# Will this change to a Trainium2 kernel pass its check?

The kernel runs 3 model parts in a row (pythia1b, helium, granmoe) on the 8 cores of one Trainium2 chip. It is written with Tile and Bass and kept as a source tree under src/, which a build step joins into one file. The check builds it, runs it in the instruction-level simulator with the race detector on, and compares the outputs with a reference. The source before the change passes.

## The change

~~~diff
--- a/src/common/order.py
+++ b/src/common/order.py
@@ -10,10 +10,14 @@
         inst.then_inc(self.sem, by)
         self.n += by
         return self, self.n
+def flat(marks):
+    for mark in marks:
+        if isinstance(mark, list):
+            yield from flat(mark)
+        elif mark is not None:
+            yield mark
 def wait(engine, *marks):
-    for mark in marks:
-        if mark is None:
-            continue
+    for mark in flat(marks):
         count, value = mark
         if value > count.entry and value > count.seen.get(engine, 0):
             engine.wait_ge(count.sem, value - count.entry)
@@ -39,8 +43,9 @@
     def __exit__(self, *exc):
         if exc[0] is None:
             for bank in self.banks.values():
-                if bank.free is not None and bank.free[1] > bank.free[0].entry:
-                    self.frees(bank.free, bank.tensor)
+                for mark in flat([bank.free]):
+                    if mark[1] > mark[0].entry:
+                        self.frees(mark, bank.tensor)
             for count, value, t in self.last.values():
                 self.done.setdefault((count.sem, value - count.entry), []).append(t[:])
             for count in self.k.counts:
--- a/src/common/rows.py
+++ b/src/common/rows.py
@@ -10,12 +10,17 @@
     there = evacuate.copy(k, nc.vector, bank, done, out, src)
     s.frees(done, *(own[j] for j in which))
     s.frees(there, rows)
-def send(k, dst, src, cols=slice(0, 256)):
-    k.x.send_home(dst[:, :, :, :], lambda r: [(dst[:, t, r, cols], src[:, t, 0, cols]) for t in range(2)])
+def send(k, dst, src):
+    k.x.send_home(dst[:, :, :, :], lambda r: [(dst[:, t, r, :], src[:, t, 0, :]) for t in range(2)])
 def send_tiles(k, rows):
     k.x.send_home(rows[:], lambda r: [(rows[:, t, j, r], rows[:, t, j, 0]) for t in range(2) for j in range(2)])
 def store(k, engines, stores):
     for _ in k.x.at_home(*engines):
         for queue, rows, out in stores:
-            queue.dma_start(out=out.rearrange("(t p) n -> p t n", p=Q), in_=rows)
+            if len(rows.shape) == 3 and len(out.shape) == 2:
+                out = out.rearrange("(t p) n -> p t n", p=Q)
+            queue.dma_start(out=out, in_=rows)
+def halves(queues, tensors, out):
+    tiles = out.rearrange("(t p) (r j f) -> t p r j f", p=Q, j=2, f=P)
+    return [(queues[t], rows[:, t], tiles[t, :, :, j]) for j, rows in enumerate(tensors) for t in range(2)]
 
--- a/src/granmoe/keys.py
+++ b/src/granmoe/keys.py
@@ -13,10 +13,10 @@
     there = evacuate.copy(k, nc.scalar if i % 2 else nc.vector, bank, done, p.kt[:, i, 0:320], bank.f[:, 0:320])
     s.frees(done, *p.keys)
     s.frees(there, p.kt)
+    return there
 def pad(k, s):
     t = k.gr.keys[2]
     s.frees(k.pool.up(k.nc.gpsimd.memset(t[64:128], 0.0)), t)
 def pairs(k, s, which):
-    for i in which:
-        pair(k, s, i)
+    return [pair(k, s, i) for i in which]
 
--- a/src/granmoe/norm.py
+++ b/src/granmoe/norm.py
@@ -1,26 +1,12 @@
 from src.common import rms, setup
 from src.common.names import ACT, ALU
-from src.common.order import wait
 from src.granmoe.config import EPS, K, ROWS
-from src.helium.config import LAST
 def rows(k, s):
-    nc, p, he = k.nc, k.gr, k.he
+    nc, p = k.nc, k.gr
     nc.scalar.preload_act_table(ACT.Sqrt)
-    bank = k.banks.next(s)
-    wait(nc.tensor, bank.free)
-    out = bank.f[:, 0:K * ROWS]
-    for r in range(8):
-        nc.tensor.matmul(out, lhsT=k.use(k.ident)[:], rhs=he.last_recv[:, r, :, :], start=r == 0, stop=False, skip_group_check=True)
-    for j in range(2):
-        inst = nc.tensor.matmul(out.rearrange("p (r j t) -> p r j t", r=4, j=2)[:, :, j, :], lhsT=k.ident[:], rhs=k.py.y[j][:, 0:4, LAST], start=False, stop=j == 1, skip_group_check=True)
-    done = k.pe.up(inst)
-    wait(nc.vector, done)
-    bank.free = there = k.dve.up(nc.vector.tensor_copy(out=p.y1[:], in_=out))
-    wait(nc.scalar, there)
     squared = k.act.up(nc.scalar.activation(out=p.sq[:], in_=p.y1[:], func=ACT.Square))
     gain = setup.columns(k, "granmoe_g_a", K).unsqueeze(2).to_broadcast([128, K, ROWS])
-    h = k.dve.up(nc.vector.tensor_tensor(out=p.h[:], in0=p.y1[:], in1=gain, op=ALU.mult), after=there)
-    s.frees(done, he.last_recv, *k.py.y)
+    h = k.dve.up(nc.vector.tensor_tensor(out=p.h[:], in0=p.y1[:], in1=gain, op=ALU.mult))
     s.frees(h, p.y1, p.h)
     s.frees(squared, p.y1)
     return h, squared
--- a/src/granmoe/plan.py
+++ b/src/granmoe/plan.py
@@ -13,7 +13,7 @@
         self.keys = [a("hm", 3072 * j, f"g_keys{j}", [P, 24, 64], BF, (8, 9)) for j in range(3)]
         self.v = [a("att", 5376 + 3072 * j, f"g_v{j}", [P, 24, 64], BF, (5, 10)) for j in range(3)]
         self.kt = a("early", 0, "g_kt", [P, PAIRS, KEYS], BF, (9, 10))
-        self.y1 = a("early", 14336, "g_y1", [P, K, ROWS], BF, (10, 11))
+        self.y1 = a("small", 0, "g_y1", [P, K, ROWS], BF, (0, 11))
         self.sq = a("early", 14720, "g_sq", [P, K, ROWS], BF, (10, 10))
         self.h = a("early", 15104, "g_h", [P, K, ROWS], BF, (10, 10))
         self.root = a("early", 15488, "g_root", [P, ROWS], F32, (10, 10))
--- a/src/granmoe/project.py
+++ b/src/granmoe/project.py
@@ -37,7 +37,7 @@
         src = bank.f[r, 2 * ROWS:3 * ROWS].rearrange("p (b d) -> p b d", d=2)[:, :, d]
         marks.append(count.up(copy(out=p.kt[r, :, 320], in_=src)))
         s.frees(marks[-1], p.qb, p.kt)
-    bank.free = marks[1]
+    bank.free = marks
     s.frees(done, p.rot, p.qkv)
     s.frees(vdone, p.qkv)
     s.frees(vbank.free, p.vn)
--- a/src/granmoe/scores.py
+++ b/src/granmoe/scores.py
@@ -1,10 +1,15 @@
-from src.common import matmul, softmax
+from src.common import softmax
+from src.common.order import wait
 from src.granmoe.config import KEYS, PAIRS
-def emit(k, s, *marks):
-    p = k.gr
+def emit(k, s, marks):
+    nc, p = k.nc, k.gr
     bank = k.banks.next(s)
     out = bank.f[0:48, 0:KEYS]
-    done = matmul.group(k, bank, out, [(p.qb[:, 48 * i:48 * i + 48], p.kt[:, i, :]) for i in range(PAIRS)], *marks)
+    wait(nc.tensor, bank.free)
+    for i in range(PAIRS):
+        wait(nc.tensor, marks[i])
+        inst = nc.tensor.matmul(out, lhsT=p.qb[:, 48 * i:48 * i + 48], rhs=p.kt[:, i, :], start=i == 0, stop=i == PAIRS - 1)
+    done = k.pe.up(inst)
     there = softmax.rows(k, bank, done, out, p.p[:], p.soft)
     s.frees(done, p.qb, p.kt)
     s.frees(there, p.p, p.soft)
--- a/src/helium/down.py
+++ b/src/helium/down.py
@@ -1,17 +1,14 @@
-from src.common import evacuate, matmul
+from src.common import matmul
 from src.common.names import ALU, P
 from src.common.order import wait
-from src.helium.config import FF, LAST, ROWS
+from src.helium.config import FF, ROWS
 def tile(k, s, d):
     nc, p = k.nc, k.he
     bank = k.banks.next(s)
     pairs = [(p.w_down[f // 2][0:n, f % 2, d * P:(d + 1) * P], p.hid[f][0:n]) for f, n in enumerate(FF)]
-    done = ready = matmul.group(k, bank, bank.f[:, 0:ROWS], pairs)
-    if d < 8:
-        ready = evacuate.copy(k, nc.scalar, bank, done, p.last[:, d, :], bank.f[:, LAST])
-        s.frees(ready, p.last)
+    done = matmul.group(k, bank, bank.f[:, 0:ROWS], pairs)
     row, part = k.py.y[d % 2], p.part[d // 8]
-    wait(nc.vector, ready)
+    wait(nc.vector, done)
     bank.free = k.dve.up(nc.vector.scalar_tensor_tensor(out=part[:, d % 8, :], in0=row[:, d // 2, :], scalar=0.125, in1=bank.f[:, 0:ROWS], op0=ALU.mult, op1=ALU.add))
     s.frees(bank.free, part, row)
     return done
--- a/src/helium/plan.py
+++ b/src/helium/plan.py
@@ -18,8 +18,6 @@
         self.hid = [a("hid", 384 * f, f"h_hid{f}", [P, ROWS], BF, (8, 9)) for f in range(len(FF))]
         self.part = [a("part", 6144 + 3072 * j, f"h_part{j}", [P, 8, ROWS], BF, (9, 10)) for j in range(2)]
         self.recv = [a("late", 3072 * j, f"h_recv{j}", [P, 8, ROWS], BF, (9, 11)) for j in range(2)]
-        self.last = a("small", 11520, "last_part", [P, 8, 24], BF, (9, 10))
-        self.last_recv = a("small", 0, "last_recv", [P, 8, 8, 24], BF, (0, 10))
         self.own = [a("small", 7680 + 384 * j, f"h_own{j}", [P, ROWS], BF, (10, 11)) for j in range(2)]
         self.rows = a("mlp", 8192, "h_rows", [96, 2, 2, 8, P], BF, (10, 11))
 
--- a/src/pythia1b/plan.py
+++ b/src/pythia1b/plan.py
@@ -36,6 +36,6 @@
         self.y = [a("late", 6144 + 3072 * j, f"y{j}", [P, 8, HALF], BF, (0, 10)) for j in range(2)]
         self.own = [[a("small", 6144 + 768 * (1 - h) + 384 * j, f"own{h}{j}", [P, HALF], BF, (5, 11)) for j in range(2)] for h in range(2)]
         self.acc = a("small", 9472, "acc", [P, HALF], F32, (6, 6))
-        self.rows = [a("mlp", 16384, "rows0", [Q, 2, 8, 256], BF, (10, 11)), a("small", 8448, "rows1", [Q, 2, 1, 256], BF, (6, 11))]
+        self.rows = [[a("mlp", 16384 + 4096 * j, f"rows0{j}", [Q, 2, 8, P], BF, (10, 11)) for j in range(2)], a("small", 8448, "rows1", [Q, 2, 1, 256], BF, (6, 11))]
         self.late_rows = k.nc.dram_tensor("late_rows", [Q, 2, 8, 256], BF)
 
--- a/src/schedule.py
+++ b/src/schedule.py
@@ -7,6 +7,7 @@
 from src.granmoe import rotation, scores as granmoe_scores
 from src.granmoe.plan import Plan as GranmoePlan
 from src.helium import down as helium_down, fold as helium_fold, gate, load as helium_load, norm as helium_norm
+from src.helium.config import LAST
 from src.helium.plan import Plan as HeliumPlan
 from src.pythia1b import down, fold, load, mix, norm, project, scores, tables, up
 from src.pythia1b.config import EARLY, LATE
@@ -16,7 +17,7 @@
     k = Kernel(tc, ins, outs)
     setup.place(k)
     k.py, k.he, k.gr = PythiaPlan(k), HeliumPlan(k), GranmoePlan(k)
-    targets = [*k.py.recv[LATE], *k.py.recv[EARLY], *k.py.y, k.he.last_recv, *k.he.recv, k.gr.recv, k.he.rows, k.py.rows[EARLY]]
+    targets = [*k.py.recv[LATE], *k.py.recv[EARLY], *k.py.y, k.gr.y1, *k.he.recv, k.gr.recv, k.he.rows, *k.py.rows[EARLY]]
     with tc.manual_schedule():
         k.nc.gpsimd.memset(k.gr.recv[:], 0.0)
         k.x = Exchange(k, [t[:] for t in targets] + [k.py.late_rows[:, :, :, :]], 17)
@@ -104,7 +105,6 @@
     with Section(k) as s:
         down.tiles(k, s, EARLY, EVEN[5:6])
         helium_down.tiles(k, s, range(8))
-    k.x.send(k.he.last_recv[:], k.he.last[:], repeat="R p d t -> S p R d t")
     k.x.scatter_parts(k.he.recv[0][:], k.he.part[0][:])
     with Section(k) as s:
         helium_down.tiles(k, s, range(8, 16))
@@ -113,50 +113,49 @@
 def granmoe(k):
     p, he = k.py, k.he
     with Section(k) as s:
-        down.tiles(k, s, EARLY, EVEN[6:])
+        down.tiles(k, s, EARLY, EVEN[6:7])
+        helium_fold.tile(k, s, 0)
+        down.tiles(k, s, EARLY, EVEN[7:])
+    k.x.send(k.gr.y1[:], he.own[0][:, LAST], repeat="R p t -> S p R t")
+    k.x.scatter_parts(p.recv[EARLY][0][:], p.part[EARLY][0][:])
     out = k.outs[0]
     rows.store(k, [ENG.SP], [(k.nc.sync, p.rows[LATE][:, :, 0], out[192:384, 0:256]),
                             (k.nc.sync, p.late_rows[:, :, 1:8].rearrange("p t r f -> p t (r f)"), out[192:384, 256:])])
     with Section(k) as s:
-        helium_fold.arrived(k, s)
-    k.x.scatter_parts(p.recv[EARLY][0][:], p.part[EARLY][0][:])
-    with Section(k) as s:
-        keys.pairs(k, s, range(12))
-        down.tiles(k, s, EARLY, ODD[:5])
-        folded = [helium_fold.tile(k, s, j) for j in range(2)]
+        down.tiles(k, s, EARLY, ODD[:4])
         h, squared = granmoe_norm.rows(k, s)
-        down.tiles(k, s, EARLY, ODD[5:6])
         root = granmoe_norm.root(k, s, squared)
         there = granmoe_project.emit(k, s, h, root)
-        rows.turn(k, s, he.own, (0, 1), he.rows, he.rows[:, :, :, 0], *folded)
-        down.tiles(k, s, EARLY, ODD[6:7])
+        down.tiles(k, s, EARLY, ODD[4:5])
+        new, _ = granmoe_project.turn(k, s, there)
+        down.tiles(k, s, EARLY, ODD[5:])
+        helium_fold.arrived(k, s)
+    k.x.scatter_parts(p.recv[EARLY][1][:], p.part[EARLY][1][:])
+    with Section(k) as s:
+        turned = keys.pairs(k, s, range(12))
+        there = granmoe_scores.emit(k, s, turned)
+        folded = helium_fold.tile(k, s, 1)
+        rows.turn(k, s, he.own, (0, 1), he.rows, he.rows[:, :, :, 0], folded)
     rows.send_tiles(k, he.rows)
     with Section(k) as s:
-        new, _ = granmoe_project.turn(k, s, there)
-        down.tiles(k, s, EARLY, ODD[7:8])
-    k.x.scatter_parts(p.recv[EARLY][1][:], p.part[EARLY][1][:])
-    with Section(k) as s:
-        there = granmoe_scores.emit(k, s)
         folded = fold.tile(k, s, EARLY, 0)
-        warm.fill(k, s, 10)
         there = granmoe_mix.turn(k, s, there)
-        rows.turn(k, s, p.own[EARLY], (0,), p.rows[EARLY], p.rows[EARLY][:, :, 0, 0:128], folded)
-    rows.send(k, p.rows[EARLY], p.rows[EARLY], slice(0, 128))
+        rows.turn(k, s, p.own[EARLY], (0,), p.rows[EARLY][0], p.rows[EARLY][0][:, :, 0], folded)
+    rows.send(k, p.rows[EARLY][0], p.rows[EARLY][0])
     with Section(k) as s:
         there = granmoe_mix.values(k, s, there, new)
-        warm.fill(k, s, 5)
+        folded = fold.tile(k, s, EARLY, 1)
         output.project(k, s, there)
     output.send(k)
+    with Section(k) as s:
+        rows.turn(k, s, p.own[EARLY], (1,), p.rows[EARLY][1], p.rows[EARLY][1][:, :, 0], folded)
+    rows.send(k, p.rows[EARLY][1], p.rows[EARLY][1])
 def ends(k):
     p = k.py
     with Section(k) as s:
-        folded = fold.tile(k, s, EARLY, 1)
-        rows.turn(k, s, p.own[EARLY], (1,), p.rows[EARLY], p.rows[EARLY][:, :, 0, 128:256], folded)
-    rows.send(k, p.rows[EARLY], p.rows[EARLY], slice(128, 256))
-    with Section(k) as s:
-        warm.fill(k, s, 16)
+        warm.fill(k, s, 24)
         output.finish(k, s)
     k.nc.scalar.dma_start(out=k.outs[2][:, :], in_=k.gr.rows[:])
     rows.store(k, [ENG.SP], [(k.nc.sync, k.he.rows[:].rearrange("p t j r f -> p t (j r f)"), k.outs[1][:, :]),
-                            (k.nc.sync, p.rows[EARLY][:].rearrange("p t r f -> p t (r f)"), k.outs[0][0:192, :])])
+                            *rows.halves([k.nc.sync] * 2, p.rows[EARLY], k.outs[0][0:192, :])])
 
~~~

## Review

The diff reorders the granmoe and ends functions of src/schedule.py, moves g_y1 to the "small" region and lets bank.free hold a list. Starting from the schedule hunks: in what order do the sends, sections and tile users stand in the old src/schedule.py around lines 85 to 165?

~~~text
$ cat -n src/schedule.py | sed -n '84,163p'
84	    rows.send(k, p.late_rows, p.rows[LATE])
85	def helium(k):
86	    with Section(k) as s:
87	        k.nc.scalar.preload_act_table(ACT.Sqrt)
88	        gains = helium_norm.gains(k, s)
89	        down.tiles(k, s, EARLY, EVEN[:5], k.nc.scalar)
90	        total = helium_norm.squares(k, s)
91	        first = [gate.first_products(k, s, gains), *(gate.products(k, s, f) for f in (1, 2))]
92	        root = helium_norm.root(k, s, total)
93	        for f, made in enumerate(first):
94	            gate.finish(k, s, f, *made, root)
95	        gate.tiles(k, s, (3,), root)
96	    with Section(k) as s:
97	        gate.tiles(k, s, (4, 5, 6), root)
98	        keys.pad(k, s)
99	        k.stream.run(s, helium_load.down(k))
100	        k.stream.run(s, granmoe_load.output(k))
101	        k.stream.run(s, granmoe_load.cache(k, "k"))
102	        k.stream.run(s, granmoe_load.projections(k))
103	        k.stream.run(s, granmoe_load.cache(k, "v"))
104	    with Section(k) as s:
105	        down.tiles(k, s, EARLY, EVEN[5:6])
106	        helium_down.tiles(k, s, range(8))
107	    k.x.send(k.he.last_recv[:], k.he.last[:], repeat="R p d t -> S p R d t")
108	    k.x.scatter_parts(k.he.recv[0][:], k.he.part[0][:])
109	    with Section(k) as s:
110	        helium_down.tiles(k, s, range(8, 16))
111	        output.zeros(k, s)
112	    k.x.scatter_parts(k.he.recv[1][:], k.he.part[1][:])
113	def granmoe(k):
114	    p, he = k.py, k.he
115	    with Section(k) as s:
116	        down.tiles(k, s, EARLY, EVEN[6:])
117	    out = k.outs[0]
118	    rows.store(k, [ENG.SP], [(k.nc.sync, p.rows[LATE][:, :, 0], out[192:384, 0:256]),
119	                            (k.nc.sync, p.late_rows[:, :, 1:8].rearrange("p t r f -> p t (r f)"), out[192:384, 256:])])
120	    with Section(k) as s:
121	        helium_fold.arrived(k, s)
122	    k.x.scatter_parts(p.recv[EARLY][0][:], p.part[EARLY][0][:])
123	    with Section(k) as s:
124	        keys.pairs(k, s, range(12))
125	        down.tiles(k, s, EARLY, ODD[:5])
126	        folded = [helium_fold.tile(k, s, j) for j in range(2)]
127	        h, squared = granmoe_norm.rows(k, s)
128	        down.tiles(k, s, EARLY, ODD[5:6])
129	        root = granmoe_norm.root(k, s, squared)
130	        there = granmoe_project.emit(k, s, h, root)
131	        rows.turn(k, s, he.own, (0, 1), he.rows, he.rows[:, :, :, 0], *folded)
132	        down.tiles(k, s, EARLY, ODD[6:7])
133	    rows.send_tiles(k, he.rows)
134	    with Section(k) as s:
135	        new, _ = granmoe_project.turn(k, s, there)
136	        down.tiles(k, s, EARLY, ODD[7:8])
137	    k.x.scatter_parts(p.recv[EARLY][1][:], p.part[EARLY][1][:])
138	    with Section(k) as s:
139	        there = granmoe_scores.emit(k, s)
140	        folded = fold.tile(k, s, EARLY, 0)
141	        warm.fill(k, s, 10)
142	        there = granmoe_mix.turn(k, s, there)
143	        rows.turn(k, s, p.own[EARLY], (0,), p.rows[EARLY], p.rows[EARLY][:, :, 0, 0:128], folded)
144	    rows.send(k, p.rows[EARLY], p.rows[EARLY], slice(0, 128))
145	    with Section(k) as s:
146	        there = granmoe_mix.values(k, s, there, new)
147	        warm.fill(k, s, 5)
148	        output.project(k, s, there)
149	    output.send(k)
150	def ends(k):
151	    p = k.py
152	    with Section(k) as s:
153	        folded = fold.tile(k, s, EARLY, 1)
154	        rows.turn(k, s, p.own[EARLY], (1,), p.rows[EARLY], p.rows[EARLY][:, :, 0, 128:256], folded)
155	    rows.send(k, p.rows[EARLY], p.rows[EARLY], slice(128, 256))
156	    with Section(k) as s:
157	        warm.fill(k, s, 16)
158	        output.finish(k, s)
159	    k.nc.scalar.dma_start(out=k.outs[2][:, :], in_=k.gr.rows[:])
160	    rows.store(k, [ENG.SP], [(k.nc.sync, k.he.rows[:].rearrange("p t j r f -> p t (j r f)"), k.outs[1][:, :]),
161	                            (k.nc.sync, p.rows[EARLY][:].rearrange("p t r f -> p t (r f)"), k.outs[0][0:192, :])])
~~~

The old schedule showed helium_fold.arrived between the row store and the EARLY scatter, after both he.recv scatters; now helium_fold.tile 0 runs in the section before it. Following k.py, k.he and k.gr plans from the diff: which tiles does the whole tree declare by region and offset, and where is Exchange defined?

~~~text
$ grep -rnE 'a\("(small|early|mlp|late)"|class Exchange|def (arrived|scatter_parts|send|send_home|at_home|repeat)\b' src
src/common/rows.py:13:def send(k, dst, src, cols=slice(0, 256)):
src/common/exchange.py:6:class Exchange:
src/common/exchange.py:14:    def send(self, dst, src, **pattern):
src/common/exchange.py:19:    def scatter_parts(self, dst, src):
src/common/exchange.py:23:    def send_home(self, whole, pairs):
src/common/exchange.py:36:    def at_home(self, *engines):
src/pythia1b/plan.py:6:        self.w_k = a("early", 0, "w_k", [P, K, 256], BF, (0, 2))
src/pythia1b/plan.py:7:        self.w_q = a("early", 8192, "w_q", [P, K, 256], BF, (0, 2))
src/pythia1b/plan.py:8:        self.w_v = a("early", 16384, "w_v", [P, K, 256], BF, (0, 2))
src/pythia1b/plan.py:9:        self.x = [a("early", 24576 + 4096 * i, f"x{i}", [P, 2048], BF, (0, 1)) for i in range(3)]
src/pythia1b/plan.py:10:        self.xt = a("early", 36864, "xt", [P, K, ROWS], BF, (1, 2))
src/pythia1b/plan.py:11:        self.ha = a("early", 49152, "ha", [P, K, ROWS], BF, (1, 2))
src/pythia1b/plan.py:13:        self.w_o = a("mlp", 0, "w_o", [P, 2, 2048], BF, (0, 10))
src/pythia1b/plan.py:14:        self.w_up = [a("mlp", 8192 * (1 + i), f"w_up{i}", [P, 4, 1024], BF, (0, 6)) for i in range(4)]
src/pythia1b/plan.py:15:        self.w_down = [a("mlp", 8192 * (5 + i), f"w_down{i}", [P, 2, 2048], BF, (0, 10)) for i in range(4)]
src/pythia1b/plan.py:34:        self.recv = [None, [a("late", 3072 * j, f"recv1{j}", [P, 8, HALF], BF, (0, 6)) for j in range(2)]]
src/pythia1b/plan.py:36:        self.y = [a("late", 6144 + 3072 * j, f"y{j}", [P, 8, HALF], BF, (0, 10)) for j in range(2)]
src/pythia1b/plan.py:37:        self.own = [[a("small", 6144 + 768 * (1 - h) + 384 * j, f"own{h}{j}", [P, HALF], BF, (5, 11)) for j in range(2)] for h in range(2)]
src/pythia1b/plan.py:38:        self.acc = a("small", 9472, "acc", [P, HALF], F32, (6, 6))
src/pythia1b/plan.py:39:        self.rows = [a("mlp", 16384, "rows0", [Q, 2, 8, 256], BF, (10, 11)), a("small", 8448, "rows1", [Q, 2, 1, 256], BF, (6, 11))]
src/granmoe/output.py:19:def send(k):
src/granmoe/plan.py:12:        self.w_o = a("mlp", 36864, "g_w_o", [P, 2, 1024], BF, (8, 10))
src/granmoe/plan.py:15:        self.kt = a("early", 0, "g_kt", [P, PAIRS, KEYS], BF, (9, 10))
src/granmoe/plan.py:16:        self.y1 = a("early", 14336, "g_y1", [P, K, ROWS], BF, (10, 11))
src/granmoe/plan.py:17:        self.sq = a("early", 14720, "g_sq", [P, K, ROWS], BF, (10, 10))
src/granmoe/plan.py:18:        self.h = a("early", 15104, "g_h", [P, K, ROWS], BF, (10, 10))
src/granmoe/plan.py:19:        self.root = a("early", 15488, "g_root", [P, ROWS], F32, (10, 10))
src/granmoe/plan.py:20:        self.qkv = a("early", 15584, "g_qkv", [P, 2, ROWS], BF, (10, 10))
src/granmoe/plan.py:21:        self.qb = a("early", 15680, "g_qb", [P, PAIRS * 52], BF, (10, 10))
src/granmoe/plan.py:22:        self.vn = a("early", 16928, "g_vn", [ROWS, 64], BF, (10, 10))
src/granmoe/plan.py:23:        self.p = a("early", 17056, "g_p", [48, KEYS], BF, (10, 10))
src/granmoe/plan.py:24:        self.pt = a("early", 17728, "g_pt", [P, 3, 48], BF, (10, 10))
src/granmoe/plan.py:25:        self.mix = a("early", 18016, "g_mix", [P, 2, ROWS], BF, (10, 10))
src/granmoe/plan.py:26:        self.y2 = a("early", 18112, "g_y2", [P, K, ROWS], BF, (11, 11))
src/granmoe/plan.py:27:        self.rows = a("early", 18496, "g_rows", [ROWS, 1024], BF, (11, 11))
src/granmoe/plan.py:28:        self.soft = a("early", 20544, "g_soft", [48, 4], F32, (10, 10))
src/granmoe/plan.py:29:        self.recv = a("small", 3072, "g_recv", [P, 8, 192], BF, (0, 11))
src/helium/plan.py:6:        self.w_gate = [a("early", at, f"w_gate{i}", [P, K, PARTS[i][1]], BF, (3, 8)) for i, at in enumerate((0, 32768))]
src/helium/plan.py:7:        self.w_up = [a("early", at, f"h_w_up{i}", [P, K, PARTS[i][1]], BF, (3, 8)) for i, at in enumerate((16384, 44544))]
src/helium/plan.py:8:        self.w_down = [a("mlp", 8192 * (1 + i), f"h_w_down{i}", [P, 2, 2048], BF, (8, 9)) for i in range(3)]
(53 lines in all)
~~~

The old schedule gave the order of sections; the diff changes wait and the Section exit. In src/common/order.py, how do counts, entry values, seen values and frees act, and would keys.pair in another Section than the reader keep its marks valid?

~~~text
$ cat -n src/common/order.py | sed -n '1,75p'
1	class Count:
2	    def __init__(self, tc, name):
3	        self.name, self.sem = name, tc.alloc_semaphore(name)
4	        self.n = 0
5	        self.entry = 0
6	        self.seen = {}
7	    def up(self, inst, after=None, by=1):
8	        if after is not None and after[1] > after[0].entry:
9	            inst.wait_op(after[0].sem, after[1] - after[0].entry, "sem-ge")
10	        inst.then_inc(self.sem, by)
11	        self.n += by
12	        return self, self.n
13	def wait(engine, *marks):
14	    for mark in marks:
15	        if mark is None:
16	            continue
17	        count, value = mark
18	        if value > count.entry and value > count.seen.get(engine, 0):
19	            engine.wait_ge(count.sem, value - count.entry)
20	            count.seen[engine] = value
21	class Section:
22	    def __init__(self, k):
23	        self.k, self.done, self.last, self.constants = k, {}, {}, {}
24	    def __enter__(self):
25	        for count in self.k.counts:
26	            count.entry = count.n
27	            count.seen = {}
28	        self.guard = self.k.tc.tile_critical(done=self.done)
29	        self.guard.__enter__()
30	        self.banks = {}
31	        self.k.section = self
32	        return self
33	    def frees(self, mark, *tensors):
34	        count, value = mark
35	        assert value > count.entry, "a mark from before this section"
36	        for t in tensors:
37	            before = self.last.get((t.name, count.name))
38	            self.last[t.name, count.name] = (count, max(value, before[1] if before else 0), t)
39	    def __exit__(self, *exc):
40	        if exc[0] is None:
41	            for bank in self.banks.values():
42	                if bank.free is not None and bank.free[1] > bank.free[0].entry:
43	                    self.frees(bank.free, bank.tensor)
44	            for count, value, t in self.last.values():
45	                self.done.setdefault((count.sem, value - count.entry), []).append(t[:])
46	            for count in self.k.counts:
47	                if count.n > count.entry:
48	                    self.done.setdefault((count.sem, count.n - count.entry), [])
49	            if self.done:
50	                self.done[next(iter(self.done))].extend(t[:] for t in self.constants.values())
51	            self.k.section = None
52	        return self.guard.__exit__(*exc)
~~~

The lines of src/common/order.py showed seen is kept per engine, frees per tile and count, and a mark from an earlier Section is skipped by wait. The grep named src/common/exchange.py lines 6 to 36. How do send, scatter_parts, send_home and at_home bind a target index or size to the call order, and what do they order?

~~~text
$ cat -n src/common/exchange.py | sed -n '1,70p'
1	from concourse import bass
2	from concourse.replica_groups import get_cc_xor_peer_info
3	from src.common.names import CORES, ENG
4	ALL = [list(range(CORES))]
5	ARMS = 128
6	class Exchange:
7	    def __init__(self, k, targets, slots):
8	        self.k = k
9	        self.guard = k.tc.collective(replica_groups=ALL, shared_outs=targets, sems=slots)
10	        self.cc = self.guard.__enter__()
11	        self.slot = 0
12	    def close(self):
13	        self.guard.__exit__(None, None, None)
14	    def send(self, dst, src, **pattern):
15	        sem = self.cc.sems[self.slot]
16	        self.slot += 1
17	        inc = self.cc.remote_dma_broadcast_einops(dst, src, remote_sem=sem, **pattern)
18	        self.cc.wait_inc(sem, inc, acquire=[dst])
19	    def scatter_parts(self, dst, src):
20	        self.send(dst, src, rearrange="R p S t -> S p R t")
21	    def gather_tiles(self, dst, src):
22	        self.send(dst, src, repeat="R p t -> S p R t")
23	    def send_home(self, whole, pairs):
24	        sem = self.cc.sems[self.slot]
25	        self.slot += 1
26	        for arm in self.k.tc.SwitchCoreId([ENG.Pool], n=ARMS):
27	            rank = arm.logical % CORES
28	            if rank:
29	                peer = get_cc_xor_peer_info(arm.logical, rank)
30	                to = dict(rid=peer.peer_routing_id, pnc=peer.peer_pid, write_sem=sem.sem)
31	                pieces = [([bass.Src(src)], [bass.Dst(dst, **to)]) for dst, src in pairs(rank)]
32	                self.cc.remote_dma_fused([bass.RemoteDMATransfer(dma_engine_mask=peer.peer_dma_mask, pieces=pieces)])
33	            else:
34	                masks = (get_cc_xor_peer_info(arm.logical + r, r).peer_dma_mask for r in range(1, CORES))
35	                self.cc.wait_inc(sem, sum(mask.bit_count() for mask in masks), acquire=[whole])
36	    def at_home(self, *engines):
37	        for arm in self.k.tc.SwitchCoreId(engines, n=ARMS):
38	            if arm.logical % CORES == 0:
39	                yield
~~~

The diff lets bank.free be a list in project.py and drops the per-tile last copy in down.py. Following the list-valued bank.free of the diff: which lines of src/common build, wait on or index bank.free?

~~~text
$ grep -rnE '\.free\b|vbank|bank = |marks' src
src/common/evacuate.py:6:        bank.free = k.act.up(engine.copy(out=out, in_=in_))
src/common/evacuate.py:8:        bank.free = k.dve.up(engine.tensor_copy(out=out, in_=in_))
src/common/evacuate.py:9:    return bank.free
src/common/evacuate.py:13:        bank.free = k.act.up(engine.activation(out=out, in_=in_, func=ACT.Identity, bias=column, scale=1.0))
src/common/evacuate.py:15:        bank.free = k.dve.up(engine.tensor_scalar_add(out, in_, column))
src/common/evacuate.py:16:    return bank.free
src/common/evacuate.py:24:    bank.free = k.dve.up(inst)
src/common/evacuate.py:25:    return bank.free
src/common/evacuate.py:28:    bank.free = k.dve.up(k.nc.vector.tensor_scalar(out=out, in0=in_, scalar1=column, scalar2=factor, op0=ALU.add, op1=ALU.mult))
src/common/evacuate.py:29:    return bank.free
src/common/transpose.py:2:def into(k, bank, pairs, rows, *marks):
src/common/transpose.py:4:    wait(nc.tensor, bank.free, *marks)
src/common/warm.py:4:    bank = k.banks.next(s)
src/common/warm.py:6:    wait(k.nc.tensor, bank.free)
src/common/warm.py:9:    bank.free = k.pe.up(inst)
src/common/banks.py:7:        self.free = None
src/common/banks.py:13:        bank = self.ring[self.turn % 8]
src/common/order.py:13:def wait(engine, *marks):
src/common/order.py:14:    for mark in marks:
src/common/order.py:42:                if bank.free is not None and bank.free[1] > bank.free[0].entry:
src/common/order.py:43:                    self.frees(bank.free, bank.tensor)
src/common/rows.py:4:def turn(k, s, own, which, rows, out, *marks):
src/common/rows.py:6:    bank = k.banks.next(s)
src/common/rows.py:8:    done = transpose.into(k, bank, pairs, P, *marks)
src/common/rms.py:3:def add_squares(k, out, squares, first, last, *marks):
src/common/rms.py:5:    wait(nc.tensor, *marks)
src/common/rms.py:12:    bank.free = k.act.up(nc.scalar.activation(out=out, in_=sums, func=ACT.Sqrt, bias=eps, scale=1.0 / features))
src/common/rms.py:14:    wait(nc.vector, bank.free)
src/common/vectors.py:25:        bank = k.banks.next(s)
src/common/fold.py:4:def parts(k, bank, out, parts_, *marks):
src/common/fold.py:5:    return matmul.group(k, bank, out, [(k.use(k.ident)[:], part) for part in parts_], *marks)
src/common/matmul.py:2:def group(k, bank, out, pairs, *marks):
src/common/matmul.py:4:    wait(nc.tensor, bank.free, *marks)
src/common/softmax.py:12:    bank.free = k.act.up(nc.scalar.activation(out=out, in_=scores, func=ACT.Exp, bias=stat[:, 0:1], scale=scale, accum_out=stat[:, 1:2]))
src/common/softmax.py:13:    wait(nc.vector, bank.free)
src/pythia1b/down.py:6:    bank = k.banks.next(s)
src/pythia1b/mix.py:6:    bank = k.banks.next(s)
src/pythia1b/mix.py:25:        bank = k.banks.next(s)
src/pythia1b/norm.py:26:    bank = k.banks.next(s)
src/pythia1b/norm.py:31:    s.frees(bank.free, p.xt)
(112 lines in all)
~~~

The diff makes keys.pair return its copy mark and scores.emit wait marks[i] before each matmul. Following that hunk: in src/granmoe/keys.py, which engine copies each pair, and are both columns 0 to 319 and column 320 of kt written before the scores read them?

~~~text
$ cat -n src/granmoe/keys.py | sed -n '1,25p'
1	from src.common import evacuate
2	from src.common.names import P
3	from src.common.order import wait
4	from src.granmoe.config import TILES
5	def pair(k, s, i):
6	    nc, p = k.nc, k.gr
7	    bank = k.banks.next(s)
8	    wait(nc.tensor, bank.free)
9	    for j, n in TILES:
10	        src = p.keys[j][:, 2 * i:2 * i + 2, :].rearrange("p b e -> p (b e)")
11	        inst = nc.tensor.matmul(bank.f[:, P * j:P * j + n], lhsT=src, rhs=k.use(k.ident)[:, 0:n], start=True, stop=True)
12	    done = k.pe.up(inst)
13	    there = evacuate.copy(k, nc.scalar if i % 2 else nc.vector, bank, done, p.kt[:, i, 0:320], bank.f[:, 0:320])
14	    s.frees(done, *p.keys)
15	    s.frees(there, p.kt)
16	def pad(k, s):
17	    t = k.gr.keys[2]
18	    s.frees(k.pool.up(k.nc.gpsimd.memset(t[64:128], 0.0)), t)
19	def pairs(k, s, which):
20	    for i in which:
21	        pair(k, s, i)
~~~

src/common/exchange.py showed each send takes the next slot and announces its arrivals with wait_inc, and no line there shows a remote send asking whether the target is free. The diff moves helium_fold.arrived after the EARLY scatter of part 0. In src/helium/fold.py, what does arrived wait for, and what does tile read and write?

~~~text
$ cat -n src/helium/fold.py | sed -n '1,40p'
1	from src.common import evacuate, fold
2	from src.helium.config import ROWS
3	def arrived(k, s):
4	    p = k.he
5	    s.frees(k.pool.up(k.nc.gpsimd.tensor_copy(out=p.seen[:], in_=p.recv[1][0:1, 0, 0:16])), p.seen, p.recv[1])
6	def tile(k, s, j):
7	    p = k.he
8	    bank = k.banks.next(s)
9	    done = fold.parts(k, bank, bank.f[:, 0:ROWS], [p.recv[j][:, r, :] for r in range(8)])
10	    there = evacuate.copy(k, k.nc.vector, bank, done, p.own[j][:], bank.f[:, 0:ROWS])
11	    s.frees(done, p.recv[j])
12	    s.frees(there, p.own[j])
13	    return there
~~~

Hazards open: remote landing in recv[EARLY] before the peer stops using those bytes; keys read after phase 9; own[0][:, LAST] sent strided; y1 at small 0; list-valued bank.free. Following the plan lines of the diff: where do recv, part, hm, small and att tiles lie, and what are LAST, EARLY and KEYS?

~~~text
$ grep -rnE '^(LAST|EARLY|LATE|KEYS|ROWS|K|EVEN|ODD|PAIRS|EPS|TILES|HALF|Q)\b.*=|a\("(hm|att|part|small|late|hid|ln|mid)"|self\.recv|self\.part|recv\[EARLY\]|recv\[0\]|EARLY, LATE' src
src/schedule.py:12:from src.pythia1b.config import EARLY, LATE
src/schedule.py:14:EVEN, ODD = range(0, 16, 2), range(1, 16, 2)
src/schedule.py:19:    targets = [*k.py.recv[LATE], *k.py.recv[EARLY], *k.py.y, k.he.last_recv, *k.he.recv, k.gr.recv, k.he.rows, k.py.rows[EARLY]]
src/schedule.py:108:    k.x.scatter_parts(k.he.recv[0][:], k.he.part[0][:])
src/schedule.py:122:    k.x.scatter_parts(p.recv[EARLY][0][:], p.part[EARLY][0][:])
src/schedule.py:137:    k.x.scatter_parts(p.recv[EARLY][1][:], p.part[EARLY][1][:])
src/common/setup.py:4:EPS = (1e-6, 1e-5)
src/common/rows.py:3:Q = 96
src/pythia1b/config.py:1:ROWS, K = 384, 16
src/pythia1b/config.py:2:HALF = 192
src/pythia1b/config.py:3:LATE, EARLY = 1, 0
src/pythia1b/config.py:4:Q = 96
src/pythia1b/config.py:5:EPS = 1e-5
src/pythia1b/plan.py:12:        self.hm = a("hm", 0, "hm", [P, K, ROWS], BF, (1, 6))
src/pythia1b/plan.py:16:        self.stats = a("att", 5376, "stats", [P, 3, 4, 6], F32, (1, 1))
src/pythia1b/plan.py:17:        self.mv = a("att", 5664, "mv", [P, 3, 5], F32, (1, 1))
src/pythia1b/plan.py:20:        self.xc = a("att", 2304, "xc", [P, 3, 256], BF, (1, 6))
src/pythia1b/plan.py:21:        self.angles = [a("att", 1536 + 384 * i, f"angles{i}", [P, 3, 64], BF, (0, 1)) for i in range(2)]
src/pythia1b/plan.py:22:        self.xct = a("att", 0, "xct", [P, 2, ROWS], BF, (0, 11))
src/pythia1b/plan.py:23:        self.cos = a("att", 3840, "cos", [64, ROWS], BF, (0, 2))
src/pythia1b/plan.py:24:        self.sin = a("att", 4608, "sin", [64, ROWS], BF, (0, 2))
src/pythia1b/plan.py:25:        self.k = a("att", 5376, "k", [P, 2, ROWS], BF, (2, 4))
src/pythia1b/plan.py:26:        self.q = a("att", 6912, "q", [P, 2, ROWS], BF, (2, 4))
src/pythia1b/plan.py:27:        self.v = a("att", 8448, "v", [P, 3, 256], BF, (2, 4))
src/pythia1b/plan.py:28:        self.turn = a("att", 9984, "turn", [64, 2, ROWS], F32, (2, 2))
src/pythia1b/plan.py:29:        self.p = [a("att", 9984 + 768 * i, f"p{i}", [Q, ROWS], BF, (3, 4)) for i in range(4)]
src/pythia1b/plan.py:30:        self.pt = [a("att", 3840, "pt_early", [P, 2, HALF], BF, (4, 4)), a("att", 13056, "pt_late", [P, 3, HALF], BF, (4, 4))]
src/pythia1b/plan.py:31:        self.mix = [a("att", 1536, "mix_early", [P, 2, HALF], BF, (4, 10)), a("att", 4608, "mix_late", [P, 2, HALF], BF, (4, 5))]
src/pythia1b/plan.py:32:        self.hid = [[a("hid", 3072 * (1 - h) + 384 * f, f"hid{h}{f}", [P, HALF], BF, (4, 5) if h else (6, 10)) for f in range(FF_TILES)] for h in range(2)]
src/pythia1b/plan.py:33:        self.part = [[a("part", 3072 * j, f"part{h}{j}", [P, 8, HALF], BF, (5, 6) if h else (7, 11)) for j in range(2)] for h in range(2)]
src/pythia1b/plan.py:34:        self.recv = [None, [a("late", 3072 * j, f"recv1{j}", [P, 8, HALF], BF, (0, 6)) for j in range(2)]]
src/pythia1b/plan.py:35:        self.recv[0] = [a(*at, f"recv0{j}", [P, 8, HALF], BF, life) for j, (at, life) in enumerate(((("att", 2304), (7, 11)), (("mlp", 24576), (10, 11))))]
src/pythia1b/plan.py:36:        self.y = [a("late", 6144 + 3072 * j, f"y{j}", [P, 8, HALF], BF, (0, 10)) for j in range(2)]
src/pythia1b/plan.py:37:        self.own = [[a("small", 6144 + 768 * (1 - h) + 384 * j, f"own{h}{j}", [P, HALF], BF, (5, 11)) for j in range(2)] for h in range(2)]
src/pythia1b/plan.py:38:        self.acc = a("small", 9472, "acc", [P, HALF], F32, (6, 6))
src/pythia1b/plan.py:39:        self.rows = [a("mlp", 16384, "rows0", [Q, 2, 8, 256], BF, (10, 11)), a("small", 8448, "rows1", [Q, 2, 1, 256], BF, (6, 11))]
src/granmoe/mix.py:5:TILES = [(0, 128), (1, 128), (2, 65)]
src/granmoe/config.py:1:ROWS, K = 24, 8
src/granmoe/config.py:2:PAIRS = 12
src/granmoe/config.py:3:KEYS = 321
(62 lines in all)
~~~

The grep put recv0 part 1 at mlp 24576, the h_w_down[2] bytes, and in the diff arrived precedes that send. Part 0 lies at att 2304 from phase 7. LAST was not among its 40 lines. The diff places project.emit and project.turn in one Section: does src/granmoe/project.py wait within turn for vn, qkv and bank users?

~~~text
$ cat -n src/granmoe/project.py | sed -n '1,65p'
1	from src.common import matmul
2	from src.common.names import ALU
3	from src.common.order import wait
4	from src.granmoe.config import K, ROWS
5	def emit(k, s, h, root):
6	    nc, p = k.nc, k.gr
7	    bank = k.banks.next(s)
8	    for i, w in enumerate((p.w_q, p.w_kv)):
9	        done = matmul.group(k, bank, bank.f[:, ROWS * i:ROWS * (i + 1)], [(w[:, c, :], p.h[:, c, :]) for c in range(K)], h)
10	    wait(nc.vector, done, root)
11	    factors = p.root[:].unsqueeze(1).to_broadcast([128, 2, ROWS])
12	    bank.free = k.dve.up(nc.vector.tensor_tensor(out=p.qkv[:], in0=bank.f[:, 0:2 * ROWS].rearrange("p (i b) -> p i b", i=2), in1=factors, op=ALU.mult))
13	    s.frees(done, p.h, p.w_q, p.w_kv)
14	    s.frees(bank.free, p.root, p.qkv)
15	    return bank.free
16	def turn(k, s, there):
17	    nc, p = k.nc, k.gr
18	    bank = k.banks.next(s)
19	    wait(nc.tensor, bank.free, there)
20	    for g in range(2):
21	        nc.tensor.matmul(bank.f[:, ROWS * g:ROWS * (g + 1)], lhsT=p.rot[:, g, :], rhs=p.qkv[:, 0, :], start=True, stop=True)
22	    done = k.pe.up(nc.tensor.matmul(bank.f[:, 2 * ROWS:3 * ROWS], lhsT=p.rot[0:64, 2, :], rhs=p.qkv[0:64, 1, :], start=True, stop=True))
23	    vbank = k.banks.next(s)
24	    wait(nc.tensor, vbank.free)
25	    vdone = k.pe.up(nc.tensor.transpose(vbank.b[0:ROWS, 0:64], p.qkv[64:128, 1, :], k.use(k.ident)[64:128, 64:128]))
26	    wait(nc.scalar, vdone)
27	    vbank.free = k.act.up(nc.scalar.copy(out=p.vn[:], in_=vbank.b[0:ROWS, 0:64]))
28	    wait(nc.sync, vbank.free)
29	    new = k.stream.load(s, p.v[2], p.v[2][64:65, :, :], p.vn[:])
30	    copies = ((nc.vector, nc.vector.tensor_copy, k.dve), (nc.scalar, nc.scalar.copy, k.act))
31	    marks = []
32	    for d, (engine, copy, count) in enumerate(copies):
33	        r = slice(64 * d, 64 * d + 64)
34	        wait(engine, done, k.mark["qb0"])
35	        src = bank.f[r, 0:2 * ROWS].rearrange("p (g b d) -> p b g d", g=2, d=2)[:, :, :, d]
36	        count.up(copy(out=p.qb[r].rearrange("p (b c) -> p b c", c=52)[:, :, 2 * d:2 * d + 2], in_=src))
37	        src = bank.f[r, 2 * ROWS:3 * ROWS].rearrange("p (b d) -> p b d", d=2)[:, :, d]
38	        marks.append(count.up(copy(out=p.kt[r, :, 320], in_=src)))
39	        s.frees(marks[-1], p.qb, p.kt)
40	    bank.free = marks[1]
41	    s.frees(done, p.rot, p.qkv)
42	    s.frees(vdone, p.qkv)
43	    s.frees(vbank.free, p.vn)
44	    s.frees(new, p.vn)
45	    return new, marks
~~~

Still open: the value of LAST, and who else holds small 0 to 384, small 7680 to 8448 and the hm bytes of g_keys, since earlier lists stopped at 40 lines. Which helium and granmoe lines set those, and does any line place a tile there in a later phase?

~~~text
$ grep -rnE 'a\("(hm|small)"|^LAST|\("small"|\("hm"|LAST\b.*slice|seen =|def a\b|lambda region|k\.at|k\.tile|def place' src
src/common/arena.py:28:    def place(self, region, at, name, shape, dtype, phases):
src/common/order.py:6:        self.seen = {}
src/common/order.py:27:            count.seen = {}
src/common/setup.py:5:def place(k):
src/pythia1b/plan.py:12:        self.hm = a("hm", 0, "hm", [P, K, ROWS], BF, (1, 6))
src/pythia1b/plan.py:37:        self.own = [[a("small", 6144 + 768 * (1 - h) + 384 * j, f"own{h}{j}", [P, HALF], BF, (5, 11)) for j in range(2)] for h in range(2)]
src/pythia1b/plan.py:38:        self.acc = a("small", 9472, "acc", [P, HALF], F32, (6, 6))
src/pythia1b/plan.py:39:        self.rows = [a("mlp", 16384, "rows0", [Q, 2, 8, 256], BF, (10, 11)), a("small", 8448, "rows1", [Q, 2, 1, 256], BF, (6, 11))]
src/granmoe/plan.py:13:        self.keys = [a("hm", 3072 * j, f"g_keys{j}", [P, 24, 64], BF, (8, 9)) for j in range(3)]
src/granmoe/plan.py:29:        self.recv = a("small", 3072, "g_recv", [P, 8, 192], BF, (0, 11))
src/build.py:181:    def place(name):
src/helium/config.py:5:LAST = slice(168, 192)
src/helium/plan.py:13:        self.sq = [a("hm", 9216 + 1536 * i, f"sq{i}", [P, 4, ROWS], BF, (8, 8)) for i in range(2)]
src/helium/plan.py:14:        self.acc = a("small", 9472, "h_acc", [P, 2, ROWS], F32, (8, 8))
src/helium/plan.py:15:        self.sums = a("small", 11008, "h_sums", [P, ROWS], BF, (8, 8))
src/helium/plan.py:16:        self.seen = a("small", 9472, "h_seen", [1, 16], BF, (10, 10))
src/helium/plan.py:21:        self.last = a("small", 11520, "last_part", [P, 8, 24], BF, (9, 10))
src/helium/plan.py:22:        self.last_recv = a("small", 0, "last_recv", [P, 8, 8, 24], BF, (0, 10))
src/helium/plan.py:23:        self.own = [a("small", 7680 + 384 * j, f"h_own{j}", [P, ROWS], BF, (10, 11)) for j in range(2)]
~~~

src/helium/config.py:5 gives LAST as slice(168, 192), contiguous; the small and hm lists show nobody later on those bytes; project.turn waits there on the tensor engine. Open: leftover users of removed names and readers of y1. Which src/ lines still use last_recv, he.last, y1 or rows[EARLY]?

~~~text
$ grep -rnE 'last_recv|he\.last|p\.last|\.y1\b|y1\[|LAST\b|rows\[EARLY\]|rows\.send\(|keys\.pairs?\(|rms\.(root|add|inv|[a-z_]+)\(|evacuate\.copy\(k, nc\.scalar|gather_tiles\(|x\.send\(' src
src/schedule.py:19:    targets = [*k.py.recv[LATE], *k.py.recv[EARLY], *k.py.y, k.he.last_recv, *k.he.recv, k.gr.recv, k.he.rows, k.py.rows[EARLY]]
src/schedule.py:74:    k.x.gather_tiles(p.y[0][:], p.own[LATE][0][:])
src/schedule.py:77:    k.x.gather_tiles(p.y[1][:], p.own[LATE][1][:])
src/schedule.py:84:    rows.send(k, p.late_rows, p.rows[LATE])
src/schedule.py:107:    k.x.send(k.he.last_recv[:], k.he.last[:], repeat="R p d t -> S p R d t")
src/schedule.py:124:        keys.pairs(k, s, range(12))
src/schedule.py:143:        rows.turn(k, s, p.own[EARLY], (0,), p.rows[EARLY], p.rows[EARLY][:, :, 0, 0:128], folded)
src/schedule.py:144:    rows.send(k, p.rows[EARLY], p.rows[EARLY], slice(0, 128))
src/schedule.py:154:        rows.turn(k, s, p.own[EARLY], (1,), p.rows[EARLY], p.rows[EARLY][:, :, 0, 128:256], folded)
src/schedule.py:155:    rows.send(k, p.rows[EARLY], p.rows[EARLY], slice(128, 256))
src/schedule.py:161:                            (k.nc.sync, p.rows[EARLY][:].rearrange("p t r f -> p t (r f)"), k.outs[0][0:192, :])])
src/common/exchange.py:21:    def gather_tiles(self, dst, src):
src/pythia1b/project.py:33:    return done, evacuate.copy(k, nc.scalar, bank, done, p.v[:, i, :], bank.f[:, 0:256])
src/granmoe/norm.py:5:from src.helium.config import LAST
src/granmoe/norm.py:13:        nc.tensor.matmul(out, lhsT=k.use(k.ident)[:], rhs=he.last_recv[:, r, :, :], start=r == 0, stop=False, skip_group_check=True)
src/granmoe/norm.py:15:        inst = nc.tensor.matmul(out.rearrange("p (r j t) -> p r j t", r=4, j=2)[:, :, j, :], lhsT=k.ident[:], rhs=k.py.y[j][:, 0:4, LAST], start=False, stop=j == 1, skip_group_check=True)
src/granmoe/norm.py:18:    bank.free = there = k.dve.up(nc.vector.tensor_copy(out=p.y1[:], in_=out))
src/granmoe/norm.py:20:    squared = k.act.up(nc.scalar.activation(out=p.sq[:], in_=p.y1[:], func=ACT.Square))
src/granmoe/norm.py:22:    h = k.dve.up(nc.vector.tensor_tensor(out=p.h[:], in0=p.y1[:], in1=gain, op=ALU.mult), after=there)
src/granmoe/norm.py:23:    s.frees(done, he.last_recv, *k.py.y)
src/granmoe/norm.py:24:    s.frees(h, p.y1, p.h)
src/granmoe/norm.py:25:    s.frees(squared, p.y1)
src/granmoe/norm.py:30:    summed = rms.add_squares(k, bank.f[:, 0:ROWS], [p.sq[:, c, :] for c in range(K)], True, True, bank.free, squared)
src/granmoe/norm.py:31:    there = rms.inverse_root(k, bank, summed, bank.f[:, 0:ROWS], p.root[:], 128 * K, setup.eps_column(k, EPS), ACT.Exp)
src/granmoe/output.py:28:    bank.free = there = k.dve.up(nc.vector.scalar_tensor_tensor(out=p.y2[:], in0=summed, scalar=RESIDUAL, in1=p.y1[:], op0=ALU.mult, op1=ALU.add))
src/granmoe/output.py:30:    s.frees(there, p.y1, p.y2)
src/granmoe/plan.py:16:        self.y1 = a("early", 14336, "g_y1", [P, K, ROWS], BF, (10, 11))
src/granmoe/keys.py:13:    there = evacuate.copy(k, nc.scalar if i % 2 else nc.vector, bank, done, p.kt[:, i, 0:320], bank.f[:, 0:320])
src/helium/down.py:4:from src.helium.config import FF, LAST, ROWS
src/helium/down.py:11:        ready = evacuate.copy(k, nc.scalar, bank, done, p.last[:, d, :], bank.f[:, LAST])
src/helium/down.py:12:        s.frees(ready, p.last)
src/helium/norm.py:31:    done = rms.add_squares(k, bank.f[:, 0:ROWS], [p.sums[:]], True, True, bank.free, total)
src/helium/norm.py:33:    there = rms.inverse_root(k, bank, done, bank.f[:, 0:ROWS], p.root[:], 128 * K, setup.eps_column(k, EPS), ACT.Silu)
src/helium/config.py:5:LAST = slice(168, 192)
src/helium/plan.py:22:        self.last_recv = a("small", 0, "last_recv", [P, 8, 8, 24], BF, (0, 10))
~~~

The new send has 48 contiguous bytes per partition (24 columns of BF) into y1, where the old one carried eight such groups. Following that call from src/common/exchange.py:17: which lines of the library define the broadcast send and tile_critical, and refuse a shape, alignment or shared_outs tile?

~~~text
$ grep -rnE 'def (remote_dma_broadcast_einops|tile_critical|wait_inc|collective)\b|(assert|raise|if).*(contiguous|DGE|elem_size|align|shared_out|descriptor|acquire|min_bytes|broadcast_einops)' lib/concourse
(library or docs, not printed)
~~~

The last grep over src showed the users of last_recv and he.last are lines the diff removes or rewrites, and output.py:28 reads y1 as before. The bodies of the library's broadcast send and tile_critical were not read; those two stay open. Does the check accept the changed kernel?

## Verdict

1. The change drops last_recv, sends own[0][:, LAST] into y1, defers keys.pairs and arrived, splits rows0 and makes a bank.free a list.
2. Values: each own[0] folds eight parts of 0.125*y plus product, so, rounding apart, its LAST columns are one of the eight tiles of the sum norm.py built before; LAST is slice(168, 192), and R order matches the tile order.
3. y1: small 0 to 384 (8*24*2 bytes) was inside last_recv, and no printed small tile shares it. The local reads rely on the arrivals that exchange.py:18 announces with acquire=[dst]; the body of tile_critical was not read.
4. Peer overwrite: recv0 part 1 (mlp 24576) and both rows0 halves reuse h_w_down bytes. Their sends still follow arrived on Pool, which needs he.recv[1] from the peers. Part 0 lies at att 2304, whose printed earlier tiles end by phase 6; its send follows fold 0.
5. Scores: kt columns 0 to 319 come from vector and scalar copies, and marks[i] is waited before matmul i. Column 320 is written by the same two engines in the prior Section, ahead of those copies.
6. project.turn now shares emit's Section; line 19 waits on there. The list bank.free is handled by wait and Section exit.
7. g_keys has no later hm tenant in the grep. Slots stay balanced: one send replaced by one.
8. Weightiest open risk: the library's limits on the 48-byte send were not read; gather_tiles uses the same pattern, so acceptance is likely.

Forecast: passes.

## The check

~~~text
tile_stack_pythia1b_helium_granmoe.py: 49 modules, 1379 lines
Relative error of output 0 in the simulator: 4.121e-03
Relative error of output 1 in the simulator: 4.930e-03
Relative error of output 2 in the simulator: 5.031e-03
1 passed
~~~

## What the pass rests on

The changed kernel passed with relative errors of 4.1e-03 to 5.0e-03, which answers the question of acceptance, including the 48-byte send. The candidate is the wait on marks[i] in src/granmoe/scores.py, since keys.pairs and the scores now share one Section. Does the kernel fail when that wait alone is gone?

In src/granmoe/scores.py the wait on marks[i] orders each matmul of the tensor engine after the vector or scalar copy that fills p.kt[:, i, 0:320]. Section entry cannot cover this, because copies and matmuls now share a Section. Without it, the wait on bank.free remains, and with a ring of eight banks it leads back to the copy of pair 4; later copies, such as pair 11 on the scalar engine, have no wait before the matmul that reads them. The tensor engine should read kt while it is unwritten or being written.

~~~diff
--- a/src/granmoe/scores.py
+++ b/src/granmoe/scores.py
@@ -7,7 +7,6 @@
     out = bank.f[0:48, 0:KEYS]
     wait(nc.tensor, bank.free)
     for i in range(PAIRS):
-        wait(nc.tensor, marks[i])
         inst = nc.tensor.matmul(out, lhsT=p.qb[:, 48 * i:48 * i + 48], rhs=p.kt[:, i, :], start=i == 0, stop=i == PAIRS - 1)
     done = k.pe.up(inst)
     there = softmax.rows(k, bank, done, out, p.p[:], p.soft)
~~~

The build likely succeeds and the run likely stops on g_kt, either with a RaceCondition between a copy and a score matmul or with the uninitialized read message for g_kt.

~~~text
tile_stack_pythia1b_helium_granmoe.py: 49 modules, 1378 lines
E   concourse.bass_interp.WorkerRaceCondition: Worker process crashed during simulation: 1 (exit code 1), 2 (exit code 1), 3 (exit code 1), 4 (exit code 1), 5 (exit code 1), 6 (exit code 1), 7 (exit code 1), 8 (exit code 1)
E   Worker 1 raised bass_rust.RaceCondition: Single-core race (core 0)
E   READ(timed_kernel/g_kt_224) without proper synchronization with prior op WRITE(timed_kernel/g_kt_224) which is Activation instruction #84, but this READ is only synchronized with Activation instructions through #83.
E   Prior Instruction I-2586 : ACT TensorCopy wait:S[pe]>=120 out=[dt.bfloat16@timed_kernel/g_kt_224_set+1605:[[3852, 128], [1, 320]]] in=[dt.float32@bank7_set:[[512, 128], [1, 320]]]  update:S[act]++1 layer=timed_kernel
E   Current Instruction I-2627 :  PE Matmult out=[dt.float32@bank6_set:[[512, 48], [1, 321]]] in=[dt.bfloat16@timed_kernel/g_kt_224_set+1605:[[3852, 128], [1, 321]], dt.bfloat16@timed_kernel/g_qb_230_set+240:[[624, 128], [1, 48]]] start_tensor_calc=False stop_tensor_calc=False tile_size=(128, 64) tile_position=(0, 0)  layer=timed_kernel
E   Prior WRITE AP: PhysicalAccessPattern(ap=[[3852, 128], [1, 320]], offset=1605, dtype=dt.bfloat16, dynamic_ap_info=None, memref='timed_kernel/g_kt_224', memsetref='timed_kernel/g_kt_224_set', shape_register=None, bass_ap=None)
E   Current READ AP: PhysicalAccessPattern(ap=[[3852, 128], [1, 321]], offset=1605, dtype=dt.bfloat16, dynamic_ap_info=None, memref='timed_kernel/g_kt_224', memsetref='timed_kernel/g_kt_224_set', shape_register=None, bass_ap=None)
E   Shadow view of prior WRITE:1448
E   Shadow view of current READ:1480
E   Prior Instruction Traceback:
E     File "test_sim_stack_pythia1b_helium_granmoe.py", line 1161, in test_tile_stack_pythia1b_helium_granmoe
E       _rtest()
E     File "test_sim_stack_pythia1b_helium_granmoe.py", line 867, in test_tile_stack_pythia1b_helium_granmoe
E       _ret = tile_stack_pythia1b_helium_granmoe_kernel(tc, ins, outs)
E     File "src/main.py:15, in tile_stack_pythia1b_helium_granmoe_kernel
E       schedule__run(tc, ins, outs)
E     File "src/schedule.py:28, in schedule__run
E       schedule__granmoe(k)
E     File "src/schedule.py:135, in schedule__granmoe
E       turned = granmoe_keys__pairs(k, s, range(12))
E     File "src/granmoe/keys.py:21, in granmoe_keys__pairs
E       return [granmoe_keys__pair(k, s, i) for i in which]
E     File "src/granmoe/keys.py:13, in granmoe_keys__pair
E       there = common_evacuate__copy(k, nc.scalar if i % 2 else nc.vector, bank, done, p.kt[:, i, 0:320], bank.f[:, 0:320])
E     File "src/common/evacuate.py:6, in common_evacuate__copy
E       bank.free = k.act.up(engine.copy(out=out, in_=in_))
E   Current Instruction Traceback:
E     File "test_sim_stack_pythia1b_helium_granmoe.py", line 1161, in test_tile_stack_pythia1b_helium_granmoe
E       _rtest()
E     File "test_sim_stack_pythia1b_helium_granmoe.py", line 867, in test_tile_stack_pythia1b_helium_granmoe
E       _ret = tile_stack_pythia1b_helium_granmoe_kernel(tc, ins, outs)
E     File "src/main.py:15, in tile_stack_pythia1b_helium_granmoe_kernel
E       schedule__run(tc, ins, outs)
E     File "src/schedule.py:28, in schedule__run
E       schedule__granmoe(k)
E     File "src/schedule.py:136, in schedule__granmoe
E       there = granmoe_scores__emit(k, s, turned)
E     File "src/granmoe/scores.py:10, in granmoe_scores__emit
E       inst = nc.tensor.matmul(out, lhsT=p.qb[:, 48 * i:48 * i + 48], rhs=p.kt[:, i, :], start=i == 0, stop=i == granmoe_config__PAIRS - 1)
E   caused by RuntimeError: in instruction I-2627: OpDebugInfo(OpDebugInfoData { op_name: None, tensorizer_id: None, filename: Some("tile_stack_pythia1b_helium_granmoe.py"), lineno: Some(755), bass_funcname: Some("granmoe_scores__emit"), kernel_name: Some("test_tile_stack_pythia1b_helium_granmoe:timed_kernel"), 
E   (The other workers' errors are in this exception's `raised`, and on stderr.)
1 failed
~~~

## Why

In the changed src/schedule.py, keys.pairs and granmoe_scores.emit share one Section. The vector and scalar engines copy into g_kt, and src/granmoe/scores.py makes the tensor engine wait on marks[i] before matmul i. With that wait the check passed; with that line alone removed, worker 1 raised RaceCondition: the matmul at scores.py:10 read g_kt at offset 1605, which is 5*321 and so pair 5, while synchronized with Activation only through #83, and the copy was #84. The runs do not isolate the other parts of the change, such as the y1 send, the later arrived, or the list in bank.free.

The score matmuls held when the g_kt copies stood in an earlier Section with no marks passed, and when they shared a Section with each copy's mark waited on; sharing it without those waits raced.

Read before the verdict: src/schedule.py:84-163, src/common/order.py:1-75, src/common/exchange.py:1-70, src/granmoe/keys.py:1-25, src/helium/fold.py:1-40, src/granmoe/project.py:1-65.
